# Will this change to a Trainium2 kernel pass its check?

The kernel runs 3 model parts in a row (sdxl, openelm, qwen317) on the 8 cores of one Trainium2 chip. It is written with Tile and Bass and kept as a source tree under src/, which a build step joins into one file. The check builds it, runs it in the instruction-level simulator with the race detector on, and compares the outputs with a reference. The source before the change passes.

## The change

~~~diff
--- a/src/schedule.py
+++ b/src/schedule.py
@@ -3,7 +3,7 @@
 from src.common.stream import Stream
 from src.openelm import attn as e_attn, ffn as e_ffn, hand_over, loads as e_loads, plan as e_plan, qkv as e_qkv, tables
 from src.qwen317 import ffn as q_ffn, intake as q_intake, loads as q_loads, plan as q_plan
-from src.sdxl import attn, cross_kv, ffn, loads as s_loads, plan as s_plan, qkv, rows
+from src.sdxl import attn, ffn, loads as s_loads, plan as s_plan, qkv, rows
 STEPS = ["setup", "s_self", "s_ckv", "s_mix", "s_oproj", "s_cq", "s_rows", "s_ag", "s_ffn", "s_rs", "e_in", "e_kv", "e_attn", "e_ag", "e_ffn", "e_rs",
          "q_in", "q_ag", "q_ffn", "q_rs", "q_sum", "end"]
 def plan(k):
@@ -25,7 +25,6 @@
         setup.load(k)
         attn.run(k)
         attn.exchange(k)
-        cross_kv.run(k)
         stream.go("wco", "gate", "up", hold=["opR", "ckR", "cvR"])
         rows.run(k)
         ffn.gather(k)
--- a/src/sdxl/attn.py
+++ b/src/sdxl/attn.py
@@ -38,7 +38,15 @@
         for kt in range(4):
             inst = s.pe.eng.transpose(pt[:, kt, 128 * j:128 * j + 128], t["P"][:, u % 4, 128 * kt:128 * kt + 128], t["ident"][:, :])
         self.turned[u] = s.pe.did(inst)
-        if j:
+        if hd == 4:
+            lane, cols = (s.act, s.dve)[j], slice(128 * j, 128 * j + 128)
+            n = lane.take(s.pe, self.turned[u], t["PT"][:, 2, :, cols], pt[:, :, cols])
+            s.ready(lane, n, s.k.pair[1])
+            if j:
+                self.put[hd] = lane, n
+            else:
+                s.pe.wait(lane, n)
+        elif j:
             lane = s.dve if hd % 2 else s.act
             if hd >= 2:
                 lane.wait(s.pe, self.mixed)
@@ -53,7 +61,7 @@
             v = (t["vo"], t["vr"])[kt // 2][:, kt % 2, :]
             for hd in heads:
                 p = 64 * (hd % 2)
-                inst = s.pe.eng.matmul(mp[p:p + 64, :], v[:, 64 * hd:64 * hd + 64], t["PT"][:, hd % 2, kt, :], start=kt == 0, stop=kt == 3)
+                inst = s.pe.eng.matmul(mp[p:p + 64, :], v[:, 64 * hd:64 * hd + 64], t["PT"][:, (0, 1, 0, 1, 2)[hd], kt, :], start=kt == 0, stop=kt == 3)
         self.mixed = s.pe.did(inst)
         order = lambda ap, axes: ap.rearrange(f"p ({axes}) -> p r m t", r=8, m=2)
         self.mixes[i] = s.act.take(s.pe, self.mixed, order(t["mixS"][0:m, i, :], "m r t"), order(mp[0:m, :], "r m t"))
@@ -68,6 +76,7 @@
             if slots[-1] == 2:
                 lane = (s.dve, s.act)[(n + m) % 2]
                 used[lane.name] = lane, lane.take(s.pe, s.pe.did(inst), t[f"opS{m}"][:, a:a + width], ps[:, 0:width])
+                s.ready(*used[lane.name], s.k.pair[t.uses["attn"][f"out{m}"][n] // 2])
         for lane, n in used.values():
             s.ready(lane, n, t[f"opS{m}"])
 def run(k):
@@ -82,25 +91,27 @@
             heads.scores(u)
             if u < 4:
                 warm(s, 1 + u % 2, "attn")
-            source.go(0 if u < 4 else 2 if u == 6 else 4)
+            source.go((0, 0, 0, 0, 3, 3, 2, 3, 3, 2)[u])
             heads.normalize(u - 1)
             heads.turn(u - 2)
             if u == 6:
                 heads.mix(0)
         heads.normalize(9)
         put = source.take()
+        warm(s, 3, "attn")
         heads.turn(8)
         heads.mix(1)
         heads.turn(9)
-        s.pe.wait(s.act, max(put, heads.exp[9], heads.mixes[1]))
-        heads.project(0, (0, 1))
+        s.pe.wait(s.act, max(put, heads.exp[9]))
+        heads.project(0, (0,))
         heads.mix(2)
-        heads.project(1, (0, 1))
+        s.ready(s.act, heads.mixes[2], k.pair[2])
+        heads.project(0, (1,))
         heads.project(0, (2,))
-        heads.project(1, (2,))
+        heads.project(1, (0, 1, 2))
         s.finished(s.pe, "qT", "kTo", "kTr", "vo", "vr", "P", "PT", "ident", "mixS", "s_wo", "memT", "s_wckv")
-        s.finished(s.act, "P", "PT", "mixS", "st2", *k.pair)
-        s.finished(s.dve, "P", "PT", "st2", *k.pair)
+        s.finished(s.act, "P", "PT", "mixS", "st2")
+        s.finished(s.dve, "P", "PT", "st2")
 def exchange(k):
     t = k.t
     send_groups(k, [(sums_to_owners(t["opR"], [t["opS0"], t["opS1"]], 2), [t["opR"][:]]), cross_kv.sends(k)])
--- a/src/sdxl/cross_kv.py
+++ b/src/sdxl/cross_kv.py
@@ -1,17 +1,14 @@
 from src.common.arena import BF16
-from src.common.fold import add_row, halves
-from src.common.order import section
 from src.sdxl.config import CKV, KT_MEM
 RUN = 4
 def turn(s, half):
     t, n = s.k.t, KT_MEM // 2
-    ps = t.bank("ln1", "mem", half).bitcast(BF16).rearrange("p (k n) -> p k n", k=n)
+    ps = t.bank("qkv", "mem", half).bitcast(BF16).rearrange("p (k n) -> p k n", k=n)
     for i in range(n):
         g, j = divmod(n * half + i, RUN)
         first = 128 * RUN * g + j
         inst = s.pe.eng.transpose(ps[:, i, :], t["mem"][:, first:128 * RUN * (g + 1):RUN], t["ident"][:, :])
-    m = s.pe.did(inst)
-    return lambda: s.act.take(s.pe, m, t["memT"][:, n * half:n * half + n, :], ps)
+    s.act.take(s.pe, s.pe.did(inst), t["memT"][:, n * half:n * half + n, :], ps)
 class Products:
     def __init__(self, s):
         self.s, self.i = s, 0
@@ -27,17 +24,6 @@
         n = self.s.act.take(self.s.pe, self.made, self.s.k.t["ckvS"][:, :], self.ps)
         self.s.ready(self.s.act, n, self.s.k.t["ckvS"])
         return n
-def spread(s, i, pair):
-    n, lane = add_row(s, pair, s.k.t["rows6"][:, 2 + i, :], alone=True), (s.dve, s.act)[i % 2]
-    return lane, lane.take(s.pe, n, halves(s.k.t["norm4"][:, i, :]), pair[:, :, 0:320])
-def run(k):
-    t = k.t
-    with section(k, "spread_rows") as s:
-        for i in range(4):
-            spread(s, i, t.pair_of("cross_kv", "rows", i))
-        s.finished(s.pe, "rows6", "lanes2")
-        s.finished(s.act, "norm4", *k.pair)
-        s.finished(s.dve, "norm4", *k.pair)
 def sends(k):
     t = k.t
     return [(t[dst][:], t["ckvS"][:, CKV * i:CKV * i + CKV], "repeat", "R p f -> S p R f", {}) for i, dst in enumerate(("ckR", "cvR"))], [t["ckR"][:], t["cvR"][:]]
--- a/src/sdxl/ln1.py
+++ b/src/sdxl/ln1.py
@@ -2,7 +2,6 @@
 from src.common.consts import turn_vectors, vec
 from src.common.kernel import Act, Alu
 from src.common.warm import warm
-from src.sdxl import cross_kv
 from src.sdxl.config import EPS
 def stats(s, x, st, bn):
     dve = s.dve
@@ -40,13 +39,9 @@
     t, st, dve = s.k.t, s.k.t["st1"], s.dve
     s.act.eng.preload_act_table_set("natural_log_exp_and_others")
     copy = turn_vectors(s, 0, t.bank("ln1", "vectors"))
-    warm(s, 5, "ln1")
-    put_mem = cross_kv.turn(s, 0)
-    found = []
-    for j in range(2):
-        found.append(rstd(s, st[:, 4 * j:4 * j + 4], stats(s, t[f"x{j}"], st[:, 4 * j:4 * j + 4], st[:, 8 + 24 * j:32 + 24 * j].rearrange("p (a b) -> p a b", b=6))))
-        if j == 0:
-            put_mem()
+    warm(s, 10, "ln1")
+    found = [rstd(s, st[:, 4 * j:4 * j + 4], stats(s, t[f"x{j}"], st[:, 4 * j:4 * j + 4], st[:, 8 + 24 * j:32 + 24 * j].rearrange("p (a b) -> p a b", b=6)))
+             for j in range(2)]
     normed = []
     for j in range(2):
         dve.wait(s.act, found[j])
@@ -55,7 +50,5 @@
     copied = copy()
     dve.wait(dve, copied)
     s.act.wait(dve, copied)
-    ready = turn(s, normed)
-    cross_kv.turn(s, 1)()
-    return ready
+    return turn(s, normed)
 
--- a/src/sdxl/loads.py
+++ b/src/sdxl/loads.py
@@ -8,10 +8,10 @@
     out = {"x": []}
     for j in range(2):
         out["x"].append((t[f"x{j}"], t[f"x{j}"][:, :], x[bass.ds(half * 256 + 128 * j, 128), :]))
-    out["x"] += [(t["mem"], t["mem"][:, a:a + 1024], ins["sdxl_mem"][:, a:a + 1024]) for a in (0, 1024)]
     out["qkv"] = [(t["s_w" + n], t["s_w" + n][:].rearrange("p (g j) n -> p g j n", j=2), runs(ins["sdxl_w_" + n], 5, 2)) for n in "kvq"]
-    out["ckv"] = [(t["s_wckv"], t["s_wckv"][:, i].rearrange("p (g j) n -> p g j n", j=RUN), runs(ins[n], KT_MEM // RUN, RUN))
-                  for i, n in enumerate(("sdxl_w_ck", "sdxl_w_cv"))]
+    out["ckv"] = [(t["mem"], t["mem"][:], ins["sdxl_mem"][:, :])]
+    out["ckv"] += [(t["s_wckv"], t["s_wckv"][:, i].rearrange("p (g j) n -> p g j n", j=RUN), runs(ins[n], KT_MEM // RUN, RUN))
+                   for i, n in enumerate(("sdxl_w_ck", "sdxl_w_cv"))]
     wo, dst = ins["sdxl_w_o"], t["s_wo"]
     out["wo"] = [(dst, dst[:, 0:2, :], tiles(wo[0:256, :])), (dst, dst[0:64, 2, :], wo[256:320, :])]
     for n in ("cq", "co"):
--- a/src/sdxl/plan.py
+++ b/src/sdxl/plan.py
@@ -1,11 +1,11 @@
 from src.common.arena import F32, BF16
 BANKS = {
-    "ln1": [("turned", (0, 1, 2), ()), ("vectors", (7,), ()), ("spare", (6,), ()), ("mem", (5, 3), ())],
-    "qkv": [("spare", (6,), ()), ("k", (4, 5, 6), ("spare",)), ("v", (7, 0), ()), ("q", (1, 2, 3), ())],
+    "ln1": [("turned", (0, 1, 2), ()), ("vectors", (7,), ()), ("spare", (6,), ())],
+    "qkv": [("spare", (6,), ()), ("k", (4, 5, 6), ("spare",)), ("v", (7, 0), ()), ("q", (1, 2, 3), ()), ("mem", (4, 5), ("k",))],
     "attn": [("scores", (0, 1), ()), ("turned", (2, 3), ()), ("mixed", (4, 5, 4), ()), ("spare", (7,), ()), ("product", (6,), ()),
              ("out0", (0, 1, 7), ("scores", "spare")), ("out1", (3, 5, 6), ("turned", "mixed", "product"))],
-    "cross_kv": [("rows", tuple(range(8)), ())],
-    "rows": [("sums", (0, 1), ()), ("small", (2,), ()), ("turned", (3,), ()), ("vectors", (7,), ()), ("spare", (6,), ())],
+    "rows": [("sums", (0, 1), ()), ("spread", (2, 3, 4, 5, 6, 7, 2, 3), ()), ("vectors", (4,), ("spread",)), ("small", (2,), ("spread",)),
+             ("turned", (3,), ("spread",)), ("spare", (6,), ("spread",))],
     "cross": [("keys_turned", (7, 6), ()), ("queries", (4, 5), ()), ("queries_turned", (6,), ("keys_turned",)), ("scores", (0, 1, 2), ()),
               ("turned", (0, 1, 2), ("scores",)), ("spare", (3,), ()), ("mixed", (6, 7), ("queries_turned", "keys_turned")), ("next", (4, 5), ("queries",))],
     "ffn": [("spare", (7,), ()), ("ring", tuple(range(8)), ("spare",))],
@@ -28,7 +28,7 @@
     ("resid", 133376, [128, 640], F32, "s_oproj", "end"),
     ("rows6", 166912, [2, 6, 640], BF16, "setup", "s_rows"),
     ("row_down", 135936, [2, 640], BF16, "setup", "e_in"),
-    ("norm4", 161792, [128, 4, 640], BF16, "s_ckv", "s_rows"),
+    ("norm4", 161792, [128, 4, 640], BF16, "s_rows", "s_rows"),
     ("xg", 199680, [128, 640], F32, "s_rows", "s_rows"),
     ("opR", 37120, [64, 8, 640], BF16, "s_self", "s_oproj"),
     ("ckR", 141312, [128, 8, 160], BF16, "s_self", "s_rows"),
@@ -48,8 +48,8 @@
     ("vo", 192000, [128, 2, 320], BF16, "s_self", "s_self"),
     ("vr", 193280, [128, 2, 320], BF16, "s_self", "s_self"),
     ("P", 194560, [128, 4, 512], BF16, "s_self", "s_self"),
-    ("PT", 198656, [128, 2, 4, 256], BF16, "s_self", "s_self"),
-    ("mixS", 202752, [128, 3, 256], BF16, "s_self", "s_self"),
+    ("PT", 198656, [128, 3, 4, 256], BF16, "s_self", "s_self"),
+    ("mixS", 52480, [128, 3, 256], BF16, "s_self", "s_self"),
     ("xr", 204800, [128, 640], BF16, "setup", "s_oproj"),
     ("mem", 111360, [128, 2048], BF16, "setup", "s_self"),
     ("memT", 115456, [128, 16, 128], BF16, "s_self", "s_self"),
--- a/src/sdxl/qkv.py
+++ b/src/sdxl/qkv.py
@@ -2,7 +2,7 @@
 from src.common.matmul import accumulate
 from src.common.order import section
 from src.common.warm import warm
-from src.sdxl import ln1
+from src.sdxl import cross_kv, ln1
 from src.sdxl.config import HALF, HEADS, SCALE, SLOTS
 def run(k):
     t = k.t
@@ -11,7 +11,6 @@
         s.finished(pool, "kTo")
         pool.did(pool.eng.memset(t["kTo"][64:128, 2, :], 0.0))
         ready = ln1.run(s)
-        mem_put = act.n
         warm(s, 2, "qkv")
         hT = lambda kk: t["hT"][:, kk, :]
         def project(what, i, m, n, lhs, rhs, lane, out, scale=None):
@@ -22,15 +21,20 @@
             project("k", i, m, HALF, lambda kk: t["s_wk"][:, kk, cols], hT, (act, dve)[i % 2], t["kTo"][0:m, i, :])
         s.ready(act, act.n, t["kTo"])
         s.ready(dve, dve.n, t["kTo"])
+        keys = act.n, dve.n
         for j in range(2):
             project("v", j, 128, 64 * HEADS, lambda kk: t["hT"][:, kk, 128 * j:128 * j + 128], lambda kk: t["s_wv"][:, kk, :],
                     (dve, act)[j], t["vo"][:, j, :])
         s.ready(act, act.n, t["vo"])
         s.ready(dve, dve.n, t["vo"])
-        s.pe.wait(act, mem_put)
         for i, m in enumerate(SLOTS):
+            if i == 2:
+                s.pe.wait(act, keys[0])
+                s.pe.wait(dve, keys[1])
+                cross_kv.turn(s, 0)
             cols = slice(128 * i, 128 * i + m)
             project("q", i, m, HALF, lambda kk: t["s_wq"][:, kk, cols], hT, (dve, act)[i % 2], t["qT"][0:m, i, :], SCALE)
+        cross_kv.turn(s, 1)
         s.finished(s.pe, "s_wq", "s_wk", "s_wv", "hT", "xn0", "xn1", "ident", "vstage0", "mem")
         s.finished(act, "qT", "hT", "st1", "vecs0", "epsc", "memT", *k.pair)
         s.finished(dve, "qT", "hT", "st1", "vecs0", "x0", "x1", "xn0", "xn1", *k.pair)
--- a/src/sdxl/rows.py
+++ b/src/sdxl/rows.py
@@ -1,5 +1,5 @@
 from src.common.consts import turn_vectors
-from src.common.fold import halves, layer_norm, project, start_from, turn
+from src.common.fold import add_row, halves, layer_norm, project, start_from, turn
 from src.common.order import section
 from src.common.warm import warm
 from src.sdxl import cross
@@ -10,6 +10,18 @@
     t = s.k.t
     n = layer_norm(s, sums, n, t["norm4"][:, 2 * i, :], t["norm4"][:, 2 * i + 1, :], t["xg"], xn, t["stl"], t.bank("rows", "small"), "rows", EPS)
     return turn(s, xn, n, out, t.bank("rows", "turned")), keep(s, sums)
+def spread(s):
+    t, put = s.k.t, []
+    for i in range(4):
+        pair, lane = t.pair_of("rows", "spread", i), (s.dve, s.act)[i % 2]
+        if i == 3:
+            s.pe.wait(*put[0])
+        n = add_row(s, pair, t["rows6"][:, 2 + i, :], alone=True)
+        put.append((lane, lane.take(s.pe, n, halves(t["norm4"][:, i, :]), pair[:, :, 0:320])))
+    s.pe.wait(*put[1])
+    copied = turn_vectors(s, 1, t.bank("rows", "vectors"))()
+    s.pe.wait(*put[3])
+    return copied
 def add_partial(s, pair):
     t, counts = s.k.t, []
     for b in range(2):
@@ -23,10 +35,11 @@
 def run(k):
     t = k.t
     with section(k, "rows") as s:
-        copied = turn_vectors(s, 1, t.bank("rows", "vectors"))()
         sums = t.pair_of("rows", "sums")
+        start_from(s, sums, t["xr"], t["ident"], t["rows6"][:, 0, :])
+        copied = spread(s)
+        s.pe.wait(s.dve, copied)
         warm(s, 6, "rows")
-        start_from(s, sums, t["xr"], t["ident"], t["rows6"][:, 0, :])
         n = add_partial(s, sums)
         n, kept = norm(s, sums, n, 0, t["c_xn"], t["h2T"])
         cross.turn_keys(s, copied)
~~~

## Review

The change moves mixS, enlarges PT, shifts the lifetime of norm4 and rearranges PSUM banks. It edits src/sdxl/plan.py in both the bank table and the tile table. Which tiles of this kernel part lie at which offsets, and over which steps do they live?

~~~text
$ cat -n src/sdxl/plan.py | sed -n '1,80p'
1	from src.common.arena import F32, BF16
2	BANKS = {
3	    "ln1": [("turned", (0, 1, 2), ()), ("vectors", (7,), ()), ("spare", (6,), ()), ("mem", (5, 3), ())],
4	    "qkv": [("spare", (6,), ()), ("k", (4, 5, 6), ("spare",)), ("v", (7, 0), ()), ("q", (1, 2, 3), ())],
5	    "attn": [("scores", (0, 1), ()), ("turned", (2, 3), ()), ("mixed", (4, 5, 4), ()), ("spare", (7,), ()), ("product", (6,), ()),
6	             ("out0", (0, 1, 7), ("scores", "spare")), ("out1", (3, 5, 6), ("turned", "mixed", "product"))],
7	    "cross_kv": [("rows", tuple(range(8)), ())],
8	    "rows": [("sums", (0, 1), ()), ("small", (2,), ()), ("turned", (3,), ()), ("vectors", (7,), ()), ("spare", (6,), ())],
9	    "cross": [("keys_turned", (7, 6), ()), ("queries", (4, 5), ()), ("queries_turned", (6,), ("keys_turned",)), ("scores", (0, 1, 2), ()),
10	              ("turned", (0, 1, 2), ("scores",)), ("spare", (3,), ()), ("mixed", (6, 7), ("queries_turned", "keys_turned")), ("next", (4, 5), ("queries",))],
11	    "ffn": [("spare", (7,), ()), ("ring", tuple(range(8)), ("spare",))],
12	    "sum": [("sums", (6, 7), ()), ("spare", (4,), ())],
13	}
14	REGIONS = [
15	    ("s_wq", 0, [128, 10, 320], BF16, "setup", "s_self"),
16	    ("s_wk", 6400, [128, 10, 320], BF16, "setup", "s_self"),
17	    ("s_wv", 12800, [128, 10, 320], BF16, "setup", "s_self"),
18	    ("s_wckv", 19200, [128, 2, 16, 160], BF16, "setup", "s_self"),
19	    ("s_wo", 29440, [128, 3, 1280], BF16, "setup", "s_self"),
20	    *((f"opS{m}", 47360 + 2560 * m, [128, 1280], BF16, "s_self", "s_mix") for m in range(2)),
21	    ("s_wcq", 60160, [128, 10, 1280], BF16, "setup", "s_cq"),
22	    ("s_wco", 85760, [128, 10, 1280], BF16, "setup", "s_rows"),
23	    ("s_wg", 0, [128, 10, 640], BF16, "s_mix", "s_ffn"),
24	    ("s_wu", 12800, [128, 10, 640], BF16, "s_mix", "s_ffn"),
25	    ("s_wdn", 111360, [128, 5, 1280], BF16, "s_mix", "s_ffn"),
26	    ("permS", 130304, [128, 128], BF16, "setup", "e_in"),
27	    ("stl", 132352, [128, 20], F32, "s_rows", "s_rows"),
28	    ("resid", 133376, [128, 640], F32, "s_oproj", "end"),
29	    ("rows6", 166912, [2, 6, 640], BF16, "setup", "s_rows"),
30	    ("row_down", 135936, [2, 640], BF16, "setup", "e_in"),
31	    ("norm4", 161792, [128, 4, 640], BF16, "s_ckv", "s_rows"),
32	    ("xg", 199680, [128, 640], F32, "s_rows", "s_rows"),
33	    ("opR", 37120, [64, 8, 640], BF16, "s_self", "s_oproj"),
34	    ("ckR", 141312, [128, 8, 160], BF16, "s_self", "s_rows"),
35	    ("cvR", 143872, [128, 8, 160], BF16, "s_self", "s_rows"),
36	    ("h3Ra", 146432, [128, 8, 320], BF16, "s_ag", "s_ffn"),
37	    ("h3Rb", 151552, [128, 8, 320], BF16, "s_ag", "s_ffn"),
38	    ("rsR", 156672, [128, 8, 640], BF16, "s_rs", "e_in"),
39	    ("y0R", 166912, [128, 8, 640], BF16, "s_ffn", "end"),
40	    *((f"x{j}", 156672 + 2560 * j, [128, 1280], BF16, "setup", "s_self") for j in range(2)),
41	    *((f"xn{j}", 161792 + 2560 * j, [128, 1280], BF16, "s_self", "s_self") for j in range(2)),
42	    ("st1", 132608, [128, 64], F32, "s_self", "s_self"),
43	    ("st2", 132864, [128, 30], F32, "s_self", "s_self"),
44	    ("hT", 177152, [128, 10, 256], BF16, "s_self", "s_self"),
45	    ("qT", 187392, [128, 3, 256], BF16, "s_self", "s_self"),
46	    ("kTo", 188928, [128, 3, 256], BF16, "s_self", "s_self"),
47	    ("kTr", 190464, [128, 3, 256], BF16, "s_self", "s_self"),
48	    ("vo", 192000, [128, 2, 320], BF16, "s_self", "s_self"),
49	    ("vr", 193280, [128, 2, 320], BF16, "s_self", "s_self"),
50	    ("P", 194560, [128, 4, 512], BF16, "s_self", "s_self"),
51	    ("PT", 198656, [128, 2, 4, 256], BF16, "s_self", "s_self"),
52	    ("mixS", 202752, [128, 3, 256], BF16, "s_self", "s_self"),
53	    ("xr", 204800, [128, 640], BF16, "setup", "s_oproj"),
54	    ("mem", 111360, [128, 2048], BF16, "setup", "s_self"),
55	    ("memT", 115456, [128, 16, 128], BF16, "s_self", "s_self"),
56	    ("ckvS", 146432, [128, 320], BF16, "s_self", "s_mix"),
57	    ("ckT", 179712, [128, 10, 128], BF16, "s_rows", "s_rows"),
58	    ("c_xn", 182272, [128, 640], BF16, "s_rows", "s_rows"),
59	    ("h2T", 183552, [128, 10, 64], BF16, "s_rows", "s_rows"),
60	    ("cq", 184832, [128, 640], BF16, "s_rows", "s_rows"),
61	    ("cqT", 186112, [128, 10, 64], BF16, "s_rows", "s_rows"),
62	    ("cmT", 187392, [128, 10, 64], BF16, "s_rows", "s_rows"),
63	    ("cP", 194560, [128, 10, 128], BF16, "s_rows", "s_rows"),
64	    ("cPT", 197120, [128, 10, 128], BF16, "s_rows", "s_rows"),
65	    ("stc", 132864, [128, 32], F32, "s_rows", "s_rows"),
66	    ("f_xn", 177152, [128, 640], BF16, "s_rows", "s_rows"),
67	    ("h3S", 178432, [128, 10, 64], BF16, "s_rows", "s_ag"),
68	    ("hid", 187392, [128, 5, 512], BF16, "s_ffn", "s_ffn"),
69	    ("gel", 192512, [128, 2, 512], BF16, "s_ffn", "s_ffn"),
70	    *((f"rsS{m}", 194560 + 2560 * m, [128, 1280], BF16, "s_ffn", "s_rs") for m in range(4)),
71	    ("y0", 204800, [128, 640], BF16, "e_in", "end"),
72	]
~~~

The change edits src/sdxl/attn.py so that head 4 copies half by half into a third PT slot. How do turn, mix and project order their accesses before the change?

~~~text
$ cat -n src/sdxl/attn.py | sed -n '1,80p'
1	from src.common.arena import BF16
2	from src.common.consts import make_pairs
3	from src.common.exchange import send_groups, sums_to_owners
4	from src.common.order import section
5	from src.common.softmax import divide, exponentials, minus_max
6	from src.common.warm import warm
7	from src.sdxl import cross_kv
8	from src.sdxl.config import SLOTS
9	class Heads:
10	    def __init__(self, s):
11	        self.s = s
12	        self.exp, self.norm, self.turned, self.put, self.mixes = {}, {}, {}, {}, {}
13	    def cols(self, u):
14	        st = self.s.k.t["st2"]
15	        return st[:, 3 * u:3 * u + 1], st[:, 3 * u + 1:3 * u + 2], st[:, 3 * u + 2:3 * u + 3]
16	    def scores(self, u):
17	        s, t = self.s, self.s.k.t
18	        hd, j = u // 2, u % 2
19	        i, rows = hd // 2, slice(64 * (hd % 2), 64 * (hd % 2) + 64)
20	        ps, (nmax, tot, _) = t.bank("attn", "scores", u % 2), self.cols(u)
21	        if u > 1:
22	            s.pe.wait(s.act, self.exp[u - 2])
23	        for half, keys in enumerate((t["kTo"], t["kTr"])):
24	            inst = s.pe.eng.matmul(ps[:, 256 * half:256 * half + 256], t["qT"][rows, i, 128 * j:128 * j + 128], keys[rows, i, :], start=True, stop=True)
25	        n = minus_max(s, s.pe.did(inst), ps, nmax)
26	        if u >= 4:
27	            s.act.wait(s.pe, self.turned[u - 4])
28	        self.exp[u] = exponentials(s, n, [ps], [t["P"][:, u % 4, :]], nmax, tot)
29	    def normalize(self, u):
30	        _, tot, inv = self.cols(u)
31	        self.norm[u] = divide(self.s, self.exp[u], [self.s.k.t["P"][:, u % 4, :]], tot, inv)
32	    def turn(self, u):
33	        s, t, hd, j = self.s, self.s.k.t, u // 2, u % 2
34	        pt = t.bank("attn", "turned", hd % 2).bitcast(BF16).rearrange("p (k n) -> p k n", k=4)
35	        s.pe.wait(s.dve, self.norm[u])
36	        if hd >= 2:
37	            s.pe.wait(*self.put[hd - 2])
38	        for kt in range(4):
39	            inst = s.pe.eng.transpose(pt[:, kt, 128 * j:128 * j + 128], t["P"][:, u % 4, 128 * kt:128 * kt + 128], t["ident"][:, :])
40	        self.turned[u] = s.pe.did(inst)
41	        if j:
42	            lane = s.dve if hd % 2 else s.act
43	            if hd >= 2:
44	                lane.wait(s.pe, self.mixed)
45	            self.put[hd] = lane, lane.take(s.pe, self.turned[u], t["PT"][:, hd % 2], pt)
46	    def mix(self, i):
47	        s, t, m = self.s, self.s.k.t, SLOTS[i]
48	        heads = range(2 * i, 2 * i + m // 64)
49	        for hd in heads:
50	            s.pe.wait(*self.put[hd])
51	        mp = t.bank("attn", "mixed", i)[:, 0:256]
52	        for kt in range(4):
53	            v = (t["vo"], t["vr"])[kt // 2][:, kt % 2, :]
54	            for hd in heads:
55	                p = 64 * (hd % 2)
56	                inst = s.pe.eng.matmul(mp[p:p + 64, :], v[:, 64 * hd:64 * hd + 64], t["PT"][:, hd % 2, kt, :], start=kt == 0, stop=kt == 3)
57	        self.mixed = s.pe.did(inst)
58	        order = lambda ap, axes: ap.rearrange(f"p ({axes}) -> p r m t", r=8, m=2)
59	        self.mixes[i] = s.act.take(s.pe, self.mixed, order(t["mixS"][0:m, i, :], "m r t"), order(mp[0:m, :], "r m t"))
60	    def project(self, m, slots):
61	        s, t, used = self.s, self.s.k.t, {}
62	        for n, ps in enumerate(t.banks("attn", f"out{m}")):
63	            a, width = 512 * n, min(512, 1280 - 512 * n)
64	            for i in slots:
65	                s.pe.wait(s.act, self.mixes[i])
66	                rows = SLOTS[i]
67	                inst = s.pe.eng.matmul(ps[:, 0:width], t["mixS"][0:rows, i, 128 * m:128 * m + 128], t["s_wo"][0:rows, i, a:a + width], start=i == 0, stop=i == 2)
68	            if slots[-1] == 2:
69	                lane = (s.dve, s.act)[(n + m) % 2]
70	                used[lane.name] = lane, lane.take(s.pe, s.pe.did(inst), t[f"opS{m}"][:, a:a + width], ps[:, 0:width])
71	        for lane, n in used.values():
72	            s.ready(lane, n, t[f"opS{m}"])
73	def run(k):
74	    with section(k, "attn") as s:
75	        make_pairs(s)
76	        heads, source = Heads(s), cross_kv.Products(s)
77	        heads.scores(0)
78	        heads.scores(1)
79	        warm(s, 8, "attn")
80	        heads.normalize(0)
~~~

The SDXL table puts the larger PT at 198656 to 204800, the start of xr, and the new mixS at 52480, just past opS1. How does run order heads, and which lane does its end release?

~~~text
$ cat -n src/sdxl/attn.py | sed -n '73,106p'
73	def run(k):
74	    with section(k, "attn") as s:
75	        make_pairs(s)
76	        heads, source = Heads(s), cross_kv.Products(s)
77	        heads.scores(0)
78	        heads.scores(1)
79	        warm(s, 8, "attn")
80	        heads.normalize(0)
81	        for u in range(2, 10):
82	            heads.scores(u)
83	            if u < 4:
84	                warm(s, 1 + u % 2, "attn")
85	            source.go(0 if u < 4 else 2 if u == 6 else 4)
86	            heads.normalize(u - 1)
87	            heads.turn(u - 2)
88	            if u == 6:
89	                heads.mix(0)
90	        heads.normalize(9)
91	        put = source.take()
92	        heads.turn(8)
93	        heads.mix(1)
94	        heads.turn(9)
95	        s.pe.wait(s.act, max(put, heads.exp[9], heads.mixes[1]))
96	        heads.project(0, (0, 1))
97	        heads.mix(2)
98	        heads.project(1, (0, 1))
99	        heads.project(0, (2,))
100	        heads.project(1, (2,))
101	        s.finished(s.pe, "qT", "kTo", "kTr", "vo", "vr", "P", "PT", "ident", "mixS", "s_wo", "memT", "s_wckv")
102	        s.finished(s.act, "P", "PT", "mixS", "st2", *k.pair)
103	        s.finished(s.dve, "P", "PT", "st2", *k.pair)
104	def exchange(k):
105	    t = k.t
106	    send_groups(k, [(sums_to_owners(t["opR"], [t["opS0"], t["opS1"]], 2), [t["opR"][:]]), cross_kv.sends(k)])
~~~

The lines of attn.py call s.ready, s.finished, lane.take and lane.wait. What do these do in src/common/order.py?

~~~text
$ cat -n src/common/order.py | sed -n '1,46p'
1	from contextlib import contextmanager
2	from concourse import mybir
3	class Lane:
4	    def __init__(self, name, eng, sem):
5	        self.name, self.eng, self.sem = name, eng, sem
6	        self.start()
7	    def start(self):
8	        self.n, self.seen = 0, {}
9	    def did(self, inst):
10	        inst.then_inc(self.sem, 1)
11	        self.n += 1
12	        return self.n
13	    def wait(self, lane, n=None):
14	        n = lane.n if n is None else n
15	        if self.seen.get(lane.name, 0) < n:
16	            self.eng.wait_ge(lane.sem, n)
17	            self.seen[lane.name] = n
18	    def copy(self, out, src, scale=None):
19	        if self.name == "act":
20	            return self.did(self.eng.copy(out, src) if scale is None else self.eng.activation(out, src, mybir.ActivationFunctionType.Copy, scale=scale))
21	        if scale is None:
22	            return self.did(self.eng.tensor_copy(out, src))
23	        return self.did(self.eng.tensor_scalar(out=out, in0=src, scalar1=scale, scalar2=None, op0=mybir.AluOpType.mult))
24	    def take(self, pe, n, out, src, scale=None):
25	        self.wait(pe, n)
26	        return self.copy(out, src, scale)
27	class Section:
28	    def __init__(self, k, done):
29	        self.k, self.done, self.last = k, done, []
30	        self.pe, self.act, self.dve, self.pool = (k.lanes[n] for n in ("pe", "act", "dve", "pool"))
31	        for lane in k.lanes.values():
32	            lane.start()
33	    def ready(self, lane, n, *tensors):
34	        self.done.setdefault((lane.sem, n), []).extend(t[:] for t in tensors)
35	    def finished(self, lane, *tensors):
36	        self.last.append((lane, [self.k.t[t] if isinstance(t, str) else t for t in tensors]))
37	    def close(self):
38	        for lane, tensors in self.last:
39	            self.ready(lane, lane.n, *tensors)
40	@contextmanager
41	def section(k, name):
42	    done = {}
43	    with k.tc.tile_critical(name=name, done=done):
44	        s = Section(k, done)
45	        yield s
46	        s.close()
~~~

The change calls add_row, halves and start_from in a new order in rows.py. Which waits does src/common/fold.py hold for each?

~~~text
$ cat -n src/common/fold.py | sed -n '1,53p'
1	from src.common.arena import BF16
2	from src.common.kernel import Act, Alu
3	from src.common.warm import warm
4	def halves(ap):
5	    return ap.rearrange("p (a n) -> p a n", a=2)
6	def start_from(s, pair, resid, ident, bias):
7	    for b in range(2):
8	        s.pe.eng.matmul(pair[:, b, 0:320], ident[:, :], resid[:, 320 * b:320 * b + 320], start=True, stop=False)
9	    add_row(s, pair, bias)
10	def add_row(s, pair, row, alone=False):
11	    for b in range(2):
12	        inst = s.pe.eng.matmul(pair[:, b, 0:320], s.k.t["lanes2"][:, :], row[:, 320 * b:320 * b + 320], start=alone, stop=alone)
13	    return s.pe.did(inst)
14	def project(s, pair, lhs, w, steps, first=True):
15	    pe = s.pe
16	    for i in steps:
17	        for b in range(2):
18	            for c in range(2):
19	                col = 640 * c + 320 * b
20	                inst = pe.eng.matmul(pair[64 * c:64 * c + 64, b, 0:320], lhs(i), w(i)[:, col:col + 320],
21	                                     start=first and i == steps[0], stop=i == steps[-1])
22	    return pe.did(inst)
23	def layer_norm(s, pair, n, gain, bias, xg, xn, st, small, stage, eps):
24	    k, pe, act, dve = s.k, s.pe, s.act, s.dve
25	    bn, mom, tot = st[:, 0:12].rearrange("p (a b) -> p a b", b=6), st[:, 12:14], st[:, 14:18]
26	    warm(s, 5, stage)
27	    for b in range(2):
28	        dve.wait(pe, n[b])
29	        m = dve.did(dve.eng.bn_stats(out=bn[:, b, :], in_=pair[:, b, 0:320]))
30	    dve.wait(dve, m)
31	    dve.wait(dve, dve.did(dve.eng.bn_aggr(out=mom, in_=bn)))
32	    m = dve.did(dve.eng.scalar_tensor_tensor(out=mom[:, 1:2], in0=mom[:, 0:1], scalar=mom[:, 0:1], in1=mom[:, 1:2], op0=Alu.mult, op1=Alu.add))
33	    pe.wait(dve, m)
34	    m = pe.did(pe.eng.matmul(small[:, 0:2], k.t["pair2"][:, :], mom, start=True, stop=True))
35	    warm(s, 6, stage)
36	    dve.wait(pe, m)
37	    dve.wait(dve, dve.did(dve.eng.tensor_copy(tot[:, 0:2], small[:, 0:2])))
38	    m = dve.did(dve.eng.scalar_tensor_tensor(out=tot[:, 2:3], in0=tot[:, 0:1], scalar=tot[:, 0:1], in1=tot[:, 1:2], op0=Alu.mult, op1=Alu.subtract))
39	    act.wait(dve, m)
40	    r = tot[:, 3:4]
41	    act.wait(act, act.did(act.eng.activation(r, tot[:, 2:3], Act.Ln, scale=-1.0, bias=k.eps[eps])))
42	    a = act.did(act.eng.activation(r, r, Act.Exp, scale=-0.5))
43	    dve.wait(dve, dve.did(dve.eng.scalar_tensor_tensor(out=halves(xg[:]), in0=pair[:, :, 0:320], scalar=tot[:, 0:1], in1=halves(gain), op0=Alu.subtract, op1=Alu.mult)))
44	    dve.wait(act, a)
45	    return dve.did(dve.eng.scalar_tensor_tensor(out=xn[:], in0=xg[:], scalar=r, in1=bias, op0=Alu.mult, op1=Alu.add))
46	def turn(s, xn, n, out, bank):
47	    k, pe, dve = s.k, s.pe, s.dve
48	    ps = bank.bitcast(BF16)[:, 0:640].rearrange("p (j n) -> p j n", j=5)
49	    pe.wait(dve, n)
50	    for j in range(5):
51	        inst = pe.eng.transpose(ps[:, j, :], xn[:, 128 * j:128 * j + 128], k.t["ident"][:, :])
52	    dve.wait(pe, pe.did(inst))
53	    return dve.did(dve.eng.tensor_copy(out[:].rearrange("p (c j) n -> p j c n", c=2), ps.rearrange("p j (c n) -> p j c n", c=2)))
~~~

attn.py interleaves cross_kv.Products with the heads, and the change gives it a new pace of calls. How does Products count its matmuls, and which bank and waits does it use?

~~~text
$ cat -n src/sdxl/cross_kv.py | sed -n '1,43p'
1	from src.common.arena import BF16
2	from src.common.fold import add_row, halves
3	from src.common.order import section
4	from src.sdxl.config import CKV, KT_MEM
5	RUN = 4
6	def turn(s, half):
7	    t, n = s.k.t, KT_MEM // 2
8	    ps = t.bank("ln1", "mem", half).bitcast(BF16).rearrange("p (k n) -> p k n", k=n)
9	    for i in range(n):
10	        g, j = divmod(n * half + i, RUN)
11	        first = 128 * RUN * g + j
12	        inst = s.pe.eng.transpose(ps[:, i, :], t["mem"][:, first:128 * RUN * (g + 1):RUN], t["ident"][:, :])
13	    m = s.pe.did(inst)
14	    return lambda: s.act.take(s.pe, m, t["memT"][:, n * half:n * half + n, :], ps)
15	class Products:
16	    def __init__(self, s):
17	        self.s, self.i = s, 0
18	        self.ps = s.k.t.bank("attn", "product")[:, 0:2 * CKV]
19	    def go(self, n):
20	        s, t = self.s, self.s.k.t
21	        for kk in range(self.i, min(self.i + n, KT_MEM)):
22	            inst = s.pe.eng.matmul(self.ps.rearrange("p (a n) -> p a n", a=2), t["memT"][:, kk, :], t["s_wckv"][:, :, kk, :], start=kk == 0, stop=kk == KT_MEM - 1)
23	            if kk == KT_MEM - 1:
24	                self.made = s.pe.did(inst)
25	        self.i += n
26	    def take(self):
27	        n = self.s.act.take(self.s.pe, self.made, self.s.k.t["ckvS"][:, :], self.ps)
28	        self.s.ready(self.s.act, n, self.s.k.t["ckvS"])
29	        return n
30	def spread(s, i, pair):
31	    n, lane = add_row(s, pair, s.k.t["rows6"][:, 2 + i, :], alone=True), (s.dve, s.act)[i % 2]
32	    return lane, lane.take(s.pe, n, halves(s.k.t["norm4"][:, i, :]), pair[:, :, 0:320])
33	def run(k):
34	    t = k.t
35	    with section(k, "spread_rows") as s:
36	        for i in range(4):
37	            spread(s, i, t.pair_of("cross_kv", "rows", i))
38	        s.finished(s.pe, "rows6", "lanes2")
39	        s.finished(s.act, "norm4", *k.pair)
40	        s.finished(s.dve, "norm4", *k.pair)
41	def sends(k):
42	    t = k.t
43	    return [(t[dst][:], t["ckvS"][:, CKV * i:CKV * i + CKV], "repeat", "R p f -> S p R f", {}) for i, dst in enumerate(("ckR", "cvR"))], [t["ckR"][:], t["cvR"][:]]
~~~

The change puts the mem transposes into qkv.py on banks 4 and 5. Which lanes read those banks before, and what does the section mark as finished?

~~~text
$ cat -n src/sdxl/qkv.py | sed -n '1,39p'
1	from src.common.exchange import to_sibling
2	from src.common.matmul import accumulate
3	from src.common.order import section
4	from src.common.warm import warm
5	from src.sdxl import ln1
6	from src.sdxl.config import HALF, HEADS, SCALE, SLOTS
7	def run(k):
8	    t = k.t
9	    with section(k, "qkv") as s:
10	        act, dve, pool = s.act, s.dve, s.pool
11	        s.finished(pool, "kTo")
12	        pool.did(pool.eng.memset(t["kTo"][64:128, 2, :], 0.0))
13	        ready = ln1.run(s)
14	        mem_put = act.n
15	        warm(s, 2, "qkv")
16	        hT = lambda kk: t["hT"][:, kk, :]
17	        def project(what, i, m, n, lhs, rhs, lane, out, scale=None):
18	            ps = t.bank("qkv", what, i)[0:m, 0:n]
19	            lane.take(s.pe, accumulate(s, ps, lhs, rhs, ready, ready=ready), out, ps, scale)
20	        for i, m in enumerate(SLOTS):
21	            cols = slice(128 * i, 128 * i + m)
22	            project("k", i, m, HALF, lambda kk: t["s_wk"][:, kk, cols], hT, (act, dve)[i % 2], t["kTo"][0:m, i, :])
23	        s.ready(act, act.n, t["kTo"])
24	        s.ready(dve, dve.n, t["kTo"])
25	        for j in range(2):
26	            project("v", j, 128, 64 * HEADS, lambda kk: t["hT"][:, kk, 128 * j:128 * j + 128], lambda kk: t["s_wv"][:, kk, :],
27	                    (dve, act)[j], t["vo"][:, j, :])
28	        s.ready(act, act.n, t["vo"])
29	        s.ready(dve, dve.n, t["vo"])
30	        s.pe.wait(act, mem_put)
31	        for i, m in enumerate(SLOTS):
32	            cols = slice(128 * i, 128 * i + m)
33	            project("q", i, m, HALF, lambda kk: t["s_wq"][:, kk, cols], hT, (dve, act)[i % 2], t["qT"][0:m, i, :], SCALE)
34	        s.finished(s.pe, "s_wq", "s_wk", "s_wv", "hT", "xn0", "xn1", "ident", "vstage0", "mem")
35	        s.finished(act, "qT", "hT", "st1", "vecs0", "epsc", "memT", *k.pair)
36	        s.finished(dve, "qT", "hT", "st1", "vecs0", "x0", "x1", "xn0", "xn1", *k.pair)
37	def exchange(k):
38	    t = k.t
39	    to_sibling(k, "siblings", [(t["kTr"], t["kTo"]), (t["vr"], t["vo"])])
~~~

The change moves spread into rows.py, after start_from and ahead of add_partial. Which banks and tiles does rows.run use around it?

~~~text
$ cat -n src/sdxl/rows.py | sed -n '1,43p'
1	from src.common.consts import turn_vectors
2	from src.common.fold import halves, layer_norm, project, start_from, turn
3	from src.common.order import section
4	from src.common.warm import warm
5	from src.sdxl import cross
6	from src.sdxl.config import EPS, KT
7	def keep(s, pair):
8	    return s.dve.did(s.dve.eng.tensor_copy(halves(s.k.t["resid"][:]), pair[:, :, 0:320]))
9	def norm(s, sums, n, i, xn, out):
10	    t = s.k.t
11	    n = layer_norm(s, sums, n, t["norm4"][:, 2 * i, :], t["norm4"][:, 2 * i + 1, :], t["xg"], xn, t["stl"], t.bank("rows", "small"), "rows", EPS)
12	    return turn(s, xn, n, out, t.bank("rows", "turned")), keep(s, sums)
13	def add_partial(s, pair):
14	    t, counts = s.k.t, []
15	    for b in range(2):
16	        for g in range(4):
17	            for h in range(2):
18	                for c in range(2):
19	                    lanes = slice(64 * c + 32 * h, 64 * c + 32 * h + 32)
20	                    inst = s.pe.eng.matmul(pair[lanes, b, 0:320], t["permS"][0:64, 64 * c:64 * c + 32], t["opR"][:, 2 * g + h, 320 * b:320 * b + 320], start=False, stop=g == 3)
21	        counts.append(s.pe.did(inst))
22	    return counts
23	def run(k):
24	    t = k.t
25	    with section(k, "rows") as s:
26	        copied = turn_vectors(s, 1, t.bank("rows", "vectors"))()
27	        sums = t.pair_of("rows", "sums")
28	        warm(s, 6, "rows")
29	        start_from(s, sums, t["xr"], t["ident"], t["rows6"][:, 0, :])
30	        n = add_partial(s, sums)
31	        n, kept = norm(s, sums, n, 0, t["c_xn"], t["h2T"])
32	        cross.turn_keys(s, copied)
33	        q = cross.queries(s, n)
34	        sums = t.pair_of("cross", "next")
35	        cross.attend(s, q, kept)
36	        n = project(s, sums, lambda i: t["cmT"][:, i, :], lambda i: t["s_wco"][:, i, :], range(KT), first=False)
37	        n, kept = norm(s, sums, [n, n], 1, t["f_xn"], t["h3S"])
38	        s.ready(s.dve, n, t["h3S"])
39	        s.finished(s.pe, "opR", "permS", "xr", "rows6", "lanes2", "resid", "identf", "ident", "pair2", "h2T", "s_wco", "ckR", "cq", "cqT", "ckT",
40	                   "cvR", "cP", "cPT", "cmT", "c_xn", "f_xn", "stl", "vstage1", *k.pair)
41	        s.finished(s.act, "cq", "stl", "epsc", "stc", "cP", "cPT", "cmT", "ckT")
42	        s.finished(s.dve, "resid", "norm4", "xg", "vecs1", "h2T", "cq", "cqT", "ckT", "stc", "stl", "cP", "cPT", "cmT",
43	                   "c_xn", "f_xn", *k.pair)
~~~

The changed rows.py orders the reuse of the spread banks by waits on put and on copied, and attn.py waits mixes[0] through put. The old qkv wait on mem_put covered all Activation work in ln1. Which lane reads the turned banks in ln1.py?

~~~text
$ cat -n src/sdxl/ln1.py | sed -n '1,61p'
1	from src.common.arena import BF16
2	from src.common.consts import turn_vectors, vec
3	from src.common.kernel import Act, Alu
4	from src.common.warm import warm
5	from src.sdxl import cross_kv
6	from src.sdxl.config import EPS
7	def stats(s, x, st, bn):
8	    dve = s.dve
9	    for i in range(4):
10	        n = dve.did(dve.eng.bn_stats(out=bn[:, i, :], in_=x[:, 320 * i:320 * i + 320]))
11	    dve.wait(dve, n)
12	    return dve.did(dve.eng.bn_aggr(out=st[:, 0:2], in_=bn))
13	def rstd(s, st, n):
14	    act, r = s.act, st[:, 2:3]
15	    act.wait(s.dve, n)
16	    act.wait(act, act.did(act.eng.activation(r, st[:, 1:2], Act.Ln, bias=s.k.eps[EPS])))
17	    return act.did(act.eng.activation(r, r, Act.Exp, scale=-0.5))
18	def turn(s, normed):
19	    k, t, pe, act, dve = s.k, s.k.t, s.pe, s.act, s.dve
20	    banks = t.banks("ln1", "turned")
21	    views = [b.bitcast(BF16).rearrange("p (k n) -> p k n", k=4) for b in banks]
22	    turned, ready = {}, {}
23	    for j in range(2):
24	        pe.wait(dve, normed[j])
25	        for kk in range(10):
26	            inst = pe.eng.transpose(views[kk // 4][:, kk % 4, 128 * j:128 * j + 128], t[f"xn{j}"][:, 256 * (kk // 2) + kk % 2:256 * (kk // 2) + 256:2], t["ident"][:, :])
27	            if kk % 4 == 3 or kk == 9:
28	                turned[kk // 4] = pe.did(inst)
29	    for kk in range(10):
30	        out, src = t["hT"][:, kk, :], views[kk // 4][:, kk % 4, :]
31	        g, b = (vec(k, name, 5 * (kk % 2) + kk // 2) for name in ("sdxl_g_a", "sdxl_b_a"))
32	        if kk < 4:
33	            act.wait(pe, turned[kk // 4])
34	            ready[kk] = act, act.did(act.eng.activation(out, src, Act.Identity, bias=b, scale=g))
35	        else:
36	            dve.wait(pe, turned[kk // 4])
37	            ready[kk] = dve, dve.did(dve.eng.tensor_scalar(out=out, in0=src, scalar1=g, scalar2=b, op0=Alu.mult, op1=Alu.add))
38	    return {kk: ready[kk] for kk in (4, 0, 5, 6, 1, 7, 2, 8, 3, 9)}
39	def run(s):
40	    t, st, dve = s.k.t, s.k.t["st1"], s.dve
41	    s.act.eng.preload_act_table_set("natural_log_exp_and_others")
42	    copy = turn_vectors(s, 0, t.bank("ln1", "vectors"))
43	    warm(s, 5, "ln1")
44	    put_mem = cross_kv.turn(s, 0)
45	    found = []
46	    for j in range(2):
47	        found.append(rstd(s, st[:, 4 * j:4 * j + 4], stats(s, t[f"x{j}"], st[:, 4 * j:4 * j + 4], st[:, 8 + 24 * j:32 + 24 * j].rearrange("p (a b) -> p a b", b=6))))
48	        if j == 0:
49	            put_mem()
50	    normed = []
51	    for j in range(2):
52	        dve.wait(s.act, found[j])
53	        normed.append(dve.did(dve.eng.tensor_scalar(out=t[f"xn{j}"][:, :], in0=t[f"x{j}"][:, :], scalar1=st[:, 4 * j:4 * j + 1],
54	                                                    scalar2=st[:, 4 * j + 2:4 * j + 3], op0=Alu.subtract, op1=Alu.mult)))
55	    copied = copy()
56	    dve.wait(dve, copied)
57	    s.act.wait(dve, copied)
58	    ready = turn(s, normed)
59	    cross_kv.turn(s, 1)()
60	    return ready
~~~

The removed wait on mem_put may have covered q banks 1 and 2. Which of the ready counts does accumulate in src/common/matmul.py wait for?

~~~text
$ cat -n src/common/matmul.py | sed -n '1,34p'
1	from src.common.kernel import Alu
2	def accumulate(s, ps, lhs, rhs, steps, first=True, last=True, ready=None):
3	    steps = list(steps)
4	    for i in steps:
5	        if ready:
6	            s.pe.wait(*ready[i])
7	        inst = s.pe.eng.matmul(ps, lhs(i), rhs(i), start=first and i == steps[0], stop=last and i == steps[-1])
8	    return s.pe.did(inst) if last else None
9	def gated(s, banks, gate, up, tmp, free, out, func, gate_bias=None, up_bias=None):
10	    act, dve, (gq, gp, g), (uq, up_, u) = s.act, s.dve, gate, up
11	    act.wait(s.pe, g)
12	    act.wait(dve, free)
13	    a = act.did(act.eng.activation(tmp, gp, func, **({} if gate_bias is None else dict(bias=gate_bias))))
14	    dve.wait(s.pe, u)
15	    dve.wait(act, a)
16	    if up_bias is None:
17	        n = dve.did(dve.eng.tensor_tensor(out=out, in0=up_, in1=tmp, op=Alu.mult))
18	    else:
19	        n = dve.did(dve.eng.scalar_tensor_tensor(out=out, in0=up_, scalar=up_bias, in1=tmp, op0=Alu.add, op1=Alu.mult))
20	    if banks:
21	        banks.read(gq, act, a)
22	        banks.read(uq, dve, n)
23	    return n
24	def partial_sums(s, banks, lhs, w, steps, ready, tiles, lanes):
25	    for m, out in enumerate(tiles):
26	        used = {}
27	        for n, a in enumerate(range(0, out.shape[-1], 512)):
28	            width = min(512, out.shape[-1] - a)
29	            q, ps = banks.take()
30	            c = accumulate(s, ps[:, 0:width], lambda i: lhs(i, m), lambda i: w(i)[:, a:a + width], steps, ready=ready)
31	            lane = lanes[n % len(lanes)]
32	            used[lane.name] = banks.read(q, lane, lane.take(s.pe, c, out[:, a:a + width], ps[:, 0:width]))
33	        for lane, c in used.values():
34	            s.ready(lane, c, out)
~~~

ln1 gives each hT slice a reader count and accumulate waits them all. In rows.run the finished lists of PE and DVE hold the pairs and that of Activation does not, before and after the change. What closes cross.attend before project and the final norm?

~~~text
$ cat -n src/sdxl/cross.py | sed -n '76,91p'
76	        scored.append((ps, pe.did(inst)))
77	    pe.wait(dve, kept)
78	    start_from(s, t.pair_of("cross", "next"), t["resid"], t["identf"], t["rows6"][:, 1, :])
79	    warm(s, 2, "cross")
80	    softmax(0)
81	    softmax(1)
82	    softmax(2)
83	    put = turn(0)
84	    warm(s, 2, "cross")
85	    mix(0, put)
86	    put = turn(1)
87	    warm(s, 2, "cross")
88	    mix(1, put)
89	    put = turn(2)
90	    warm(s, 1, "cross")
91	    mix(2, put)
~~~

Open: the simulator's view of the open sums group in banks 0 and 1 during spread. Does the changed kernel pass the whole check?

## Verdict

1. The change moves mem transposes to banks 4 and 5 late in qkv, gives head 4 a third PT slot, frees pairs singly, and moves spread into rows.
2. Bytes: PT is 3*4*256*2 = 6144, so 198656 to 204800, where xr starts. mixS takes 52480 to 54016, past opS1 and below s_wcq at 60160. The printed plan shows no clash in s_self.
3. Removed mem_put wait: q banks 1 and 2 held hT sources; accumulate (matmul.py 6) waits for every ready count. Banks 4 and 5 wait for keys.
4. Head 4: PE waits for the first half's copy before the second transposes; mix(2) waits put[4]. Slot 2 has no earlier reader. Products get 3+3+2+3+3+2 = 16 steps.
5. Wait without mixes[1]: take comes after mixes[0], covering bank 4; project waits each mixes[i], covering bank 5.
6. Pairs: pair 0 ends with out0 on DVE and Activation, pair 1 with head 4 and out1, pair 2 with mixes[2] and out1, pair 3 with out0 and out1. All are listed.
7. Rows: put[0], put[1], put[3] and copied order banks 2 to 7. norm4[1] and norm4[3], written by Activation, are read after dve.wait(act, a) in fold.py 44.
8. Heaviest risk: sums stays open in banks 0 and 1 while spread runs. Spread uses other banks, and cross.py 78 to 91 already does the like. This likely holds, though no simulator line was read.

Forecast: passes.

## The check

~~~text
tile_stack_sdxl_openelm_qwen317.py: 41 modules, 1606 lines
Relative error of output 0 in the simulator: 4.892e-03
Relative error of output 1 in the simulator: 6.229e-03
Relative error of output 2 in the simulator: 7.330e-03
1 passed
~~~

## What the pass rests on

The run passed with three small errors, so the open sums group in banks 0 and 1 did no harm. The spread in rows.py reuses pair 1 for row 3 behind one wait, put[0]. Does anything else order that overwrite against the DVE copy of row 0?

In the changed src/sdxl/rows.py, spread writes row 0 into pair 1 (banks 2 and 3), and DVE copies it to norm4[0]. Row 3 uses the same pair. The old code gave each row its own pair within one section. Now the PE wait on put[0] is what keeps the row 3 matmuls behind that copy: rows 1 and 2 add no PE wait, and the later waits on put[1] and put[3] come after row 3. Without it, PE should overwrite pair 1 while DVE reads it, and the race detector should report a RaceCondition between the two.

~~~diff
--- a/src/sdxl/rows.py
+++ b/src/sdxl/rows.py
@@ -14,8 +14,6 @@
     t, put = s.k.t, []
     for i in range(4):
         pair, lane = t.pair_of("rows", "spread", i), (s.dve, s.act)[i % 2]
-        if i == 3:
-            s.pe.wait(*put[0])
         n = add_row(s, pair, t["rows6"][:, 2 + i, :], alone=True)
         put.append((lane, lane.take(s.pe, n, halves(t["norm4"][:, i, :]), pair[:, :, 0:320])))
     s.pe.wait(*put[1])
~~~

A data race: the race detector likely raises RaceCondition on pair 1, between a PE matmul of row 3 and the DVE copy of row 0, with lines from rows.py or fold.py named.

~~~text
tile_stack_sdxl_openelm_qwen317.py: 41 modules, 1604 lines
E   concourse.bass_interp.WorkerRaceCondition: Worker process crashed during simulation: 1 (exit code 1), 2 (exit code 1), 3 (exit code 1), 4 (exit code 1), 5 (exit code 1), 6 (exit code 1), 7 (exit code 1), 8 (exit code 1)
E   Worker 1 raised bass_rust.PsumBankConflict: PSUM bank conflict (core 0): DVE READ(pair1) and the earlier PE WRITE(pair1) both use PSUM bank 2, partitions 0-31, and nothing orders them: the earlier instruction is PE instruction #271 and engine DVE is only synchronized with PE instructions through #266. Two engines may not access one 2048-byte PSUM bank within the same 32-partition quadrant at the same time, reads included and whether or not their bytes overlap (here partitions 0-127 on PE and 0-127 on DVE): the bank is one single-ported RAM per partition and the hardware does not arbitrate. On trn2 the NEFF runs to completion and NRT reports TRAINIUM_NC_ERROR_TYPE_PSUM_COLLISION (NRT_EXEC_COMPLETED_WITH_ERR, code 1004), a colliding read can return corrupted data and a colliding Activation or DVE write is mostly dropped; measured for every pairing of a PE write, an Activation read or write and a DVE read or write in one block, clean across quadrants and across banks. Order the two with a semaphore wait, or put them on different banks. (neuron-cc's scheduler fences such pairs, in a 
E   Prior Instruction I-1880 :  PE Matmult out=[dt.float32@pair1_set:[[1024, 128], [1, 320]]] in=[dt.bfloat16@timed_kernel/rows6_126_set+3200:[[3840, 2], [1, 320]], dt.bfloat16@timed_kernel/lanes2_109_set:[[128, 2], [1, 128]]] start_tensor_calc=True stop_tensor_calc=True tile_size=(32, 128) tile_position=(0, 0)  layer=timed_kernel
E   Current Instruction I-1871 : DVE TensorCopy wait:S[lane_act]>=33 out=[dt.bfloat16@timed_kernel/norm4_128_set:[[2560, 128], [1, 640]]] in=[dt.float32@pair1_set:[[1024, 128], [512, 2], [1, 320]]]  update:S[lane_dve]++1 layer=timed_kernel
E   Prior WRITE AP: PhysicalAccessPattern(ap=[[1024, 128], [1, 320]], offset=0, dtype=dt.float32, dynamic_ap_info=None, memref='pair1', memsetref='pair1_set', shape_register=None, bass_ap=None)
E   Current READ AP: PhysicalAccessPattern(ap=[[1024, 128], [512, 2], [1, 320]], offset=0, dtype=dt.float32, dynamic_ap_info=None, memref='pair1', memsetref='pair1_set', shape_register=None, bass_ap=None)
E   Prior Instruction Traceback:
E     File "test_sim_stack_sdxl_openelm_qwen317.py", line 1161, in test_tile_stack_sdxl_openelm_qwen317
E       _rtest()
E     File "test_sim_stack_sdxl_openelm_qwen317.py", line 867, in test_tile_stack_sdxl_openelm_qwen317
E       _ret = tile_stack_sdxl_openelm_qwen317_kernel(tc, ins, outs)
E     File "src/main.py:13, in tile_stack_sdxl_openelm_qwen317_kernel
E       schedule__run(common_kernel__Kernel(tc, ins, outs, schedule__STEPS))
E     File "src/schedule.py:29, in schedule__run
E       sdxl_rows__run(k)
E     File "src/sdxl/rows.py:38, in sdxl_rows__run
E       copied = sdxl_rows__spread(s)
E     File "src/sdxl/rows.py:17, in sdxl_rows__spread
E       n = common_fold__add_row(s, pair, t["rows6"][:, 2 + i, :], alone=True)
E     File "src/common/fold.py:12, in common_fold__add_row
E       inst = s.pe.eng.matmul(pair[:, b, 0:320], s.k.t["lanes2"][:, :], row[:, 320 * b:320 * b + 320], start=alone, stop=alone)
E   Current Instruction Traceback:
E     File "test_sim_stack_sdxl_openelm_qwen317.py", line 1161, in test_tile_stack_sdxl_openelm_qwen317
E       _rtest()
E     File "test_sim_stack_sdxl_openelm_qwen317.py", line 867, in test_tile_stack_sdxl_openelm_qwen317
E       _ret = tile_stack_sdxl_openelm_qwen317_kernel(tc, ins, outs)
E     File "src/main.py:13, in tile_stack_sdxl_openelm_qwen317_kernel
E       schedule__run(common_kernel__Kernel(tc, ins, outs, schedule__STEPS))
E     File "src/schedule.py:29, in schedule__run
E       sdxl_rows__run(k)
E     File "src/sdxl/rows.py:38, in sdxl_rows__run
E       copied = sdxl_rows__spread(s)
E     File "src/sdxl/rows.py:18, in sdxl_rows__spread
E       put.append((lane, lane.take(s.pe, n, common_fold__halves(t["norm4"][:, i, :]), pair[:, :, 0:320])))
E     File "src/common/order.py:26, in take
E       return self.copy(out, src, scale)
E     File "src/common/order.py:22, in copy
E       return self.did(self.eng.tensor_copy(out, src))
E   (The other workers' errors are in this exception's `raised`, and on stderr.)
1 failed
~~~

## Why

In src/sdxl/rows.py, spread sends rows 0 and 3 through pair1, banks 2 and 3. DVE copies row 0 to norm4, and the PE wait on put[0] holds row 3's matmuls behind that copy. The changed kernel passed; with that wait alone removed, it failed on pair1, bank 2. The runs do not isolate the waits on put[1] and put[3], or the changes in attn.py and qkv.py.

The try's forecast named the two instructions rightly but not the error: it expected RaceCondition, and Worker 1 raised PsumBankConflict, inside WorkerRaceCondition.

To carry away: the row copies held both with a separate pair for each row, as in the source before, and with pair1 used twice behind the put[0] wait, and failed with pair1 used twice and that wait gone.

Read before the verdict: src/sdxl/plan.py:1-80, src/sdxl/attn.py:1-80, src/sdxl/attn.py:73-106, src/common/order.py:1-46, src/common/fold.py:1-53, src/sdxl/cross_kv.py:1-43, src/sdxl/qkv.py:1-39, src/sdxl/rows.py:1-43, src/sdxl/ln1.py:1-61, src/common/matmul.py:1-34, src/sdxl/cross.py:76-91.
